# Will this change to a Trainium2 kernel pass its check?

The kernel runs 3 model parts in a row (ditl, santa, persimmon) on the 8 cores of one Trainium2 chip. It is written with Tile and Bass and kept as a source tree under src/, which a build step joins into one file. The check builds it, runs it in the instruction-level simulator with the race detector on, and compares the outputs with a reference. The source before the change passes.

## The change

~~~diff
--- a/src/persimmon/layer.py
+++ b/src/persimmon/layer.py
@@ -47,14 +47,17 @@
 def maxima(env):
     softmax.maxima(env, env.persimmon)
 def exponents(env):
-    return lambda s, t: softmax.exponents(env, env.persimmon, s) if t == 0 else None
+    m = env.persimmon
+    def step(s, t):
+        if t == 0:
+            softmax.exponents(env, m, s)
+            softmax.spread(env, m, s)
+        if t == 2:
+            values.sums(env, m, s)
+    return step
 def weigh(env):
-    softmax.spread(env, env.persimmon)
-    def step(s, t):
-        m = env.persimmon
-        for f in ((values.sums, values.first), (values.rest,), (values.mixes,))[t]:
-            f(env, m, s)
-    return step
+    m, steps = env.persimmon, (values.groups, values.mixes)
+    return lambda s, t: steps[t](env, m, s) if t < 2 else None
 def mix(env, cc, slot):
     exchange.gather(cc, slot, env.persimmon.mixes[:], env.persimmon.mix[:], "R p k t -> S p R k t")
 def output(env, slot):
--- a/src/persimmon/softmax.py
+++ b/src/persimmon/softmax.py
@@ -17,13 +17,13 @@
 def exponents(env, m, s):
     s.act.up(env.nc.scalar.activation(m.p9[:], m.e9[:], ACT.Exp, scale=cfg.SCALE))
     s.free(s.act, m.p9, m.e9)
-def spread(env, m):
+def spread(env, m, s):
     nc, c = env.nc, env.consts
-    with section(env, "c_spread") as s:
-        wide = m.p9[:, :, 0:8].unsqueeze(3).broadcast_to([128, 24, 8, 8])
-        for half in range(2):
-            g = slice(12 * half, 12 * half + 12)
-            s.dve.up(nc.vector.tensor_tensor(out=m.px[:, g, 0:8, :], in0=wide[:, g], in1=c.eight[:].unsqueeze(1).unsqueeze(1).broadcast_to([128, 12, 8, 8]), op=MUL))
-        s.dve.up(nc.vector.tensor_tensor(out=m.px[:, :, 8, :], in0=m.p9[:, :, 8:9].broadcast_to([128, 24, 8]), in1=c.first8[:].unsqueeze(1).broadcast_to([128, 24, 8]), op=MUL))
-        s.free(s.dve, m.p9, m.px, c.eight, c.first8)
+    nc.vector.wait_ge(s.act.sem, s.act.n)
+    wide = m.p9[:, :, 0:8].unsqueeze(3).broadcast_to([128, 24, 8, 8])
+    for half in range(2):
+        g = slice(12 * half, 12 * half + 12)
+        s.dve.up(nc.vector.tensor_tensor(out=m.px[:, g, 0:8, :], in0=wide[:, g], in1=c.eight[:].unsqueeze(1).unsqueeze(1).broadcast_to([128, 12, 8, 8]), op=MUL))
+    s.dve.up(nc.vector.tensor_tensor(out=m.px[:, :, 8, :], in0=m.p9[:, :, 8:9].broadcast_to([128, 24, 8]), in1=c.first8[:].unsqueeze(1).broadcast_to([128, 24, 8]), op=MUL))
+    s.free(s.dve, m.p9, m.px, c.eight, c.first8)
 
--- a/src/persimmon/values.py
+++ b/src/persimmon/values.py
@@ -1,6 +1,7 @@
 from src.common.types import ADD, BF16, MUL
 def sums(env, m, s):
     nc, c, a = env.nc, env.consts, env.arena
+    nc.tensor.wait_ge(s.dve.sem, s.dve.n)
     ps, turned = a.bank(0), a.bank(2).bitcast(BF16)[0:64, 0:192]
     for h in range(4):
         nc.tensor.transpose(turned[:, 48 * h : 48 * h + 48], m.v[:, h, :], c.ident[0:48, 0:48])
@@ -15,7 +16,8 @@
     by_head = lambda ap: ap.rearrange("p (h b) -> p b h", h=4)
     by_pair = lambda ap: ap.rearrange("p (b h) -> p b h", h=4)
     s.dve.up(nc.vector.tensor_tensor(out=by_pair(m.vp[:]), in0=by_head(turned), in1=by_pair(m.vp[:]), op=MUL))
-    s.free(s.pe, m.v, c.ident, c.ones)
+    s.free(s.pe, m.v, m.px, c.ident, c.ones)
+    s.free(s.dve, m.rec, m.vp, *a.banks(0, 2))
 def part(env, m, s, j):
     nc, o, v = env.nc, env.arena.bank(1), env.stream.get(f"c_v{j}")
     for g in range(8 * j, 8 * j + 8):
@@ -24,11 +26,9 @@
             last = nc.tensor.matmul(o[:, 16 * g : 16 * g + 16], v[:, g % 8, i * 128 : (i + 1) * 128], rhs, start=i == 0, stop=i == 3)
     s.pe.up(last)
     s.free(s.pe, v, m.px, env.arena.psum[1])
-def first(env, m, s):
-    part(env, m, s, 0)
-def rest(env, m, s):
+def groups(env, m, s):
     nc, o = env.nc, env.arena.bank(1)
-    for j in (1, 2):
+    for j in range(3):
         part(env, m, s, j)
     nc.vector.wait_ge(s.pe.sem, s.pe.n)
     for rows in (slice(0, 64), slice(64, 128)):
--- a/src/santa/ffn.py
+++ b/src/santa/ffn.py
@@ -10,7 +10,7 @@
 def tokens(m, g):
     return (m.h2s1a, m.h2s1b) if g else (m.h2s0,)
 def weights(env, n, k):
-    return env.stream.get(f"b_up{n // 2}")[:, k, n % 2 * 128 : n % 2 * 128 + 128]
+    return env.stream.get(f"b_up{n // 4 * 2 + k // 8}")[:, k % 8, n % 4 * 128 : n % 4 * 128 + 128]
 def up_first(env, m, bias):
     nc, a = env.nc, env.arena
     with section(env, "b_up1", 0) as s:
@@ -46,7 +46,7 @@
         if g == 0 and part == 3:
             nc.scalar.preload_act_table(ACT.Exp)
         env.stream.go(nc.tensor)
-        s.free(s.pe, *tokens(m, g), env.stream.get(f"b_up{part}"))
+        s.free(s.pe, *tokens(m, g), *(env.stream.get(f"b_up{part // 2 * 2 + i}") for i in range(2)))
         s.free(s.act, getattr(m, f"hid{g}{part}"), m.cols)
 def down(env, m, g, nb, i, between=None):
     nc, a, hids = env.nc, env.arena, [getattr(m, f"hid{g}{i}") for i in range(4)]
--- a/src/santa/layer.py
+++ b/src/santa/layer.py
@@ -110,7 +110,6 @@
         ffn.up(env, m, 0, 0, env.b_up)
         stream.pause()
         ditl.store(env, 4)
-        persimmon.load_values(env, (1,))
         env.later += add_up(env, (1, 5), 1, (0, 2), 1, 6)
 def block_0(env):
     tc, m, c, stream = env.tc, env.santa, env.persimmon, env.stream
@@ -118,7 +117,7 @@
         ffn.up(env, m, 0, 1, env.b_up)
         stream.pause()
         ditl.store(env, 5)
-        persimmon.load_values(env, (0, 2))
+        persimmon.load_values(env, range(3))
         env.later += add_up(env, (2, 6), 1, (1, 3), 0, 7)
         ffn.up(env, m, 0, 2, env.b_up, persimmon.level(env))
         stream.pause()
@@ -142,17 +141,16 @@
         down(env, cc, 1, 0, 1, 2, persimmon.exponents(env))
         sends = add_up(env, (4,), 0, (0,), 2, 4)
         sends += add_up(env, (5,), 0, (2,), 2, 5)
-        down(env, cc, 2, 0, 3, 3, persimmon.weigh(env), lambda env: exchange.to_core_0(env, cc, *sends))
-        persimmon.mix(env, cc, 3)
+        down(env, cc, 2, 0, 3, 3, persimmon.weigh(env), lambda env: (exchange.to_core_0(env, cc, *sends), persimmon.mix(env, cc, 3)))
         store(env, 0, 0)
         store(env, 0, 2)
         one = add_up(env, (6,), 0, (1,), 2, 4)
-        warm.up(env, 10, 2, 0)
+        last = persimmon.output(env, 7)
+        warm.up(env, 8, 2, 0)
         three = add_up(env, (8,), 0, (3,), 1, 5, go=True)
-        last = persimmon.output(env, 7)
-        exchange.to_core_0(env, cc, *one, *three, last)
+        exchange.to_core_0(env, cc, *one, last, *three)
         store(env, 0, 1)
+        persimmon.finish(env)
         stream.close()
         store(env, 0, 3)
-        persimmon.finish(env)
 
--- a/src/santa/weights.py
+++ b/src/santa/weights.py
@@ -7,7 +7,8 @@
     env.stream.load("b_o", [128, 2, 2048], lambda t: [(t[:], tiled(env.ins["santa_w_o"], 0, 2))], slot=7)
 def up(env, js):
     for j in js:
-        env.stream.load(f"b_up{j}", [128, 16, 256], lambda t, j=j: [(t[:], tiled(env.ins["santa_w_up"], 0, 16, (256 * j, 256 * j + 256)))], slot=j)
+        cols = (512 * (j // 2), 512 * (j // 2) + 512)
+        env.stream.load(f"b_up{j}", [128, 8, 512], lambda t, j=j, cols=cols: [(t[:], tiled(env.ins["santa_w_up"], 8 * (j % 2), 8, cols))], slot=j)
 def down(env, js):
     for j in js:
         env.stream.load(f"b_down{j}", [128, 2, 2048], lambda t, j=j: [(t[:], tiled(env.ins["santa_w_down"], 2 * j, 2))], slot=4 + j)
~~~

## Review

The change moves the persimmon softmax spread and value sums into other steps, splits the b_up weight tiles by rows, and reorders sends at the end of src/santa/layer.py. What do block_0 and the last collective hold before the change, and in what order do the stream pauses, loads of values and sends stand?

~~~text
$ cat -n src/santa/layer.py | sed -n '80,158p'
80	        ffn.up(env, m, 1, 2, env.b_up, two.level)
81	        env.stream.pause()
82	        with section(env, "b_ln2c", 1) as s:
83	            two.turn(s, gains)
84	        exchange.gather(cc, 3, m.h2s0[:], m.h20[:], "R p k i -> S p R k i")
85	        ffn.up(env, m, 1, 3, env.b_up)
86	        env.stream.pause()
87	        out.add_bias(env, m, 0, 4)
88	def down(env, cc, slot, g, nb, i, between=None, then=None):
89	    m = env.santa
90	    part = ffn.down(env, m, g, nb, i, between)
91	    if then:
92	        then(env)
93	    exchange.scatter(cc, slot, getattr(m, f"z{nb}")[:], part[:], "R (S i) t f -> S (R i) t f", i=16)
94	    env.stream.sent(part)
95	def add_up(env, slots, g, nbs, which, b, go=False):
96	    ys = ffn.add_up(env, env.santa, g, nbs, which, b, env.persimmon.work if g else None, go)
97	    return [(slot, [env.y1[g][nb][r] for r in range(8)], y, env.y1[g][nb]) for slot, nb, y in zip(slots, nbs, ys)]
98	def store(env, g, nb):
99	    cols = slice(nb * 512, (nb + 1) * 512)
100	    with exchange.on_core_0(env):
101	        env.nc.sync.dma_start(out=env.outs[1][384 * g : 384 * g + 384, cols].rearrange("(r i) f -> r i f", i=48), in_=env.y1[g][nb])
102	def block_1(env):
103	    tc, m, stream = env.tc, env.santa, env.stream
104	    with tc.collective(replica_groups=ALL, shared_outs=[m.z0[:], m.z1[:], m.z2[:], m.z3[:]], sems=4) as cc:
105	        for i, nb in enumerate(out.ORDER):
106	            down(env, cc, i, 1, nb, i)
107	            ditl.store(env, i)
108	            if i:
109	                persimmon.load_projection(env, i - 1)
110	        ffn.up(env, m, 0, 0, env.b_up)
111	        stream.pause()
112	        ditl.store(env, 4)
113	        persimmon.load_values(env, (1,))
114	        env.later += add_up(env, (1, 5), 1, (0, 2), 1, 6)
115	def block_0(env):
116	    tc, m, c, stream = env.tc, env.santa, env.persimmon, env.stream
117	    with tc.collective(replica_groups=ALL, shared_outs=[c.hp[:], c.hs[:], c.xr[:], env.y1[1][:, :, :, :], m.z0[:]], sems=8) as cc:
118	        ffn.up(env, m, 0, 1, env.b_up)
119	        stream.pause()
120	        ditl.store(env, 5)
121	        persimmon.load_values(env, (0, 2))
122	        env.later += add_up(env, (2, 6), 1, (1, 3), 0, 7)
123	        ffn.up(env, m, 0, 2, env.b_up, persimmon.level(env))
124	        stream.pause()
125	        persimmon.norm(env)
126	        persimmon.share(env, cc, 0, 7)
127	        exchange.to_core_0(env, cc, *env.later)
128	        ffn.up(env, m, 0, 3, env.b_up)
129	        stream.pause()
130	        store(env, 1, 0)
131	        store(env, 1, 2)
132	        stream.behind(c.h, c.hp)
133	        persimmon.load_output(env)
134	        down(env, cc, 3, 0, 0, 0, persimmon.project(env), persimmon.rotate)
135	        persimmon.share_rows(env, cc, 4)
136	        store(env, 1, 1)
137	        store(env, 1, 3)
138	    landing = [m.z1[:], m.z2[:], m.z3[:], c.mixes[:], c.ys[:], env.y1[0][:, :, :, :]]
139	    with tc.collective(replica_groups=ALL, shared_outs=landing, sems=9) as cc:
140	        down(env, cc, 0, 0, 2, 1, persimmon.score(env))
141	        persimmon.maxima(env)
142	        down(env, cc, 1, 0, 1, 2, persimmon.exponents(env))
143	        sends = add_up(env, (4,), 0, (0,), 2, 4)
144	        sends += add_up(env, (5,), 0, (2,), 2, 5)
145	        down(env, cc, 2, 0, 3, 3, persimmon.weigh(env), lambda env: exchange.to_core_0(env, cc, *sends))
146	        persimmon.mix(env, cc, 3)
147	        store(env, 0, 0)
148	        store(env, 0, 2)
149	        one = add_up(env, (6,), 0, (1,), 2, 4)
150	        warm.up(env, 10, 2, 0)
151	        three = add_up(env, (8,), 0, (3,), 1, 5, go=True)
152	        last = persimmon.output(env, 7)
153	        exchange.to_core_0(env, cc, *one, *three, last)
154	        store(env, 0, 1)
155	        stream.close()
156	        store(env, 0, 3)
157	        persimmon.finish(env)
~~~

Lines 80 to 128 of src/santa/layer.py showed calls of ffn.up. How does src/santa/ffn.py walk the b_up tiles, and where does it free each of them, compared with the changed index n // 4 * 2 + k // 8?

~~~text
$ cat -n src/santa/ffn.py | sed -n '1,80p'
1	from src.common.groups import Groups
2	from src.common.section import section
3	from src.common.types import ACT, ADD
4	from src.santa import config as cfg
5	FIRST, SECOND = [*range(0, 5), *range(8, 13)], [*range(5, 8), *range(13, 16)]
6	def moving(m, g, k):
7	    if not g:
8	        return m.h2s0[:, :, k, :]
9	    return m.h2s1a[:, :, FIRST.index(k), :] if k in FIRST else m.h2s1b[:, :, SECOND.index(k), :]
10	def tokens(m, g):
11	    return (m.h2s1a, m.h2s1b) if g else (m.h2s0,)
12	def weights(env, n, k):
13	    return env.stream.get(f"b_up{n // 2}")[:, k, n % 2 * 128 : n % 2 * 128 + 128]
14	def up_first(env, m, bias):
15	    nc, a = env.nc, env.arena
16	    with section(env, "b_up1", 0) as s:
17	        for ks in (FIRST, SECOND):
18	            for n in range(4):
19	                for k in ks:
20	                    last = nc.tensor.matmul(a.bank(4 + n)[:, 0:384], weights(env, n, k), moving(m, 1, k), start=k == FIRST[0], stop=k == SECOND[-1])
21	                if ks is SECOND:
22	                    nc.scalar.wait_ge(s.pe.sem, s.pe.up(last))
23	                    s.act.up(gelu(env, m, s, 1, n, a.bank(4 + n), bias))
24	                    s.free(s.act, *a.banks(4 + n))
25	                    if n % 2:
26	                        s.free(s.act, getattr(m, f"hid1{n // 2}"))
27	        env.stream.go(nc.tensor)
28	        s.free(s.pe, m.h2s1a, m.h2s1b, *(env.stream.get(f"b_up{j}") for j in range(2)))
29	        s.free(s.act, m.cols)
30	def gelu(env, m, s, g, n, bank, bias):
31	    out = getattr(m, f"hid{g}{n // 2}")[:, n % 2, :].rearrange("p (t s i) -> p s t i", t=3, s=8)
32	    return env.nc.scalar.activation(out, bank[:, 0:384].rearrange("p (s t i) -> p s t i", s=8, t=3), ACT.Gelu_apprx_tanh, bias=m.cols[:, bias + n : bias + n + 1])
33	def up(env, m, g, part, bias, between=None):
34	    nc, a = env.nc, env.arena
35	    with section(env, f"b_up{g}{part}", part % 2) as s:
36	        groups = Groups(env, s, (4, 5))
37	        for n in (2 * part, 2 * part + 1):
38	            def matmuls(bank):
39	                for k in range(cfg.KT):
40	                    last = nc.tensor.matmul(bank[:, 0:384], weights(env, n, k), moving(m, g, k), start=k == 0, stop=k == cfg.KT - 1)
41	                return last
42	            groups.run(matmuls, (nc.scalar, s.act, lambda bank: [gelu(env, m, s, g, n, bank, bias)]))
43	            s.free(s.act, a.psum[4 + n % 2])
44	            if between and n % 2 == 0:
45	                between(s)
46	        if g == 0 and part == 3:
47	            nc.scalar.preload_act_table(ACT.Exp)
48	        env.stream.go(nc.tensor)
49	        s.free(s.pe, *tokens(m, g), env.stream.get(f"b_up{part}"))
50	        s.free(s.act, getattr(m, f"hid{g}{part}"), m.cols)
51	def down(env, m, g, nb, i, between=None):
52	    nc, a, hids = env.nc, env.arena, [getattr(m, f"hid{g}{i}") for i in range(4)]
53	    part = getattr(m, f"part{g}{nb % (4, 3)[g]}")
54	    ws = [env.stream.get(f"b_down{j}") for j in range(4)]
55	    with section(env, f"b_down{g}{nb}", i % 2) as s:
56	        groups = Groups(env, s, (6, 7) if i % 2 == 0 else (7, 6))
57	        for t in range(3):
58	            def matmuls(bank):
59	                for k in range(cfg.HID):
60	                    last = nc.tensor.matmul(bank, hids[k // 2][:, k % 2, t * 128 : (t + 1) * 128], ws[k // 2][:, k % 2, nb * 512 : (nb + 1) * 512], start=k == 0, stop=k == cfg.HID - 1)
61	                return last
62	            groups.run(matmuls, (nc.scalar, s.act, lambda bank: [nc.scalar.copy(part[:, t, :], bank)]))
63	            s.free(s.act, a.psum[groups.banks[t % 2]])
64	            out = s.act.n
65	            if between:
66	                between(s, t)
67	        env.stream.go(nc.tensor)
68	        s.free(s.pe, *hids, *ws)
69	        s.free(s.act, part, at=out)
70	    return part
71	def add_up(env, m, g, nbs, which, b, stats=None, go=False):
72	    nc, a, pair = env.nc, env.arena, nbs[0] % 2
73	    fold, ps, cols = env.consts.fold[:].rearrange("p t f -> p (t f)"), a.bank(b), slice(512 * pair, 512 * pair + 512)
74	    zs, y, x1 = [getattr(m, f"z{nb}") for nb in nbs], (m.ya, m.yb)[pair] if g else getattr(m, f"yo{nbs[0]}"), (m.x10, m.x11)[g]
75	    rows = slice(0, 128) if len(nbs) == 2 else slice(64 * (nbs[0] // 2), 64 * (nbs[0] // 2) + 64)
76	    with section(env, f"b_sum{g}{nbs[0]}", which) as s:
77	        if len(nbs) == 2:
78	            nc.tensor.matmul(ps, m.zeros[:], env.consts.blocks[0:1].rearrange("p b f -> p (b f)"), start=True, stop=False, skip_group_check=True)
79	        for t in range(3):
80	            f = fold[:, 48 * t : min(48 * t + 64, 144)]
~~~

Lines 28 and 49 of src/santa/ffn.py free the b_up tiles. Where are tiled, section and its free defined?

~~~text
$ grep -rnE 'def tiled|def section|def free|def up\(|class Section|class Counter|def on_core_0|def to_core_0|def gather|def scatter|def settle|def broadcast' src
src/ditl/weights.py:12:def up(env, js):
src/ditl/ffn.py:8:def up(env, m):
src/ditl/qkv.py:71:def free(env, m, s, xs, banks):
src/common/warm.py:11:def up(env, n, bank, which=0):
src/common/section.py:6:    def up(self, inst, by=1):
src/common/section.py:10:class Section:
src/common/section.py:15:    def free(self, count, *tensors, at=None):
src/common/section.py:18:def section(env, name, which=0):
src/common/weights.py:1:def tiled(w, first, n, cols=None):
src/common/weights.py:4:def broadcast(vector, n, rows=128):
src/common/exchange.py:12:def gather(cc, slot, dst, src, pattern, wait=True, acquire=None):
src/common/exchange.py:15:def scatter(cc, slot, dst, src, pattern, wait=True, acquire=None, **sizes):
src/common/exchange.py:18:def settle(env, source):
src/common/exchange.py:23:def to_core_0(env, cc, *sends):
src/common/exchange.py:42:def on_core_0(env):
src/santa/weights.py:8:def up(env, js):
src/santa/ffn.py:33:def up(env, m, g, part, bias, between=None):
src/santa/out.py:35:    def free(self, s):
~~~

The diff changes exponents and weigh in src/persimmon/layer.py, and moves the call of finish ahead of stream.close. What does src/persimmon/layer.py hold for load_values, mix, output and finish before the change?

~~~text
$ cat -n src/persimmon/layer.py | sed -n '1,80p'
1	from src.common import consts, exchange
2	from src.persimmon import keys, ln, out, plan, prepare, proj, scores, softmax, values, weights
3	from src.persimmon import rotate as turns
4	def load(env):
5	    m = env.persimmon = env.arena.table("c", plan.TABLE)
6	    prepare.load(env, m)
7	def coefficients(env):
8	    for t in (env.santa.ya, env.santa.yb, env.persimmon.work):
9	        env.nc.gpsimd.memset(t[:], 1.0)
10	    prepare.coefficients(env, env.persimmon)
11	    consts.ready_pool(env)
12	def turn_keys(env, ns, which):
13	    keys.turn(env, env.persimmon, ns, which)
14	def load_projection(env, i):
15	    weights.projection(env, i)
16	def load_values(env, js):
17	    weights.values(env, js)
18	def load_output(env):
19	    weights.out(env)
20	def level(env):
21	    m = env.santa
22	    return lambda s: ln.level(env, env.persimmon, s, (m.ya, m.yb), m.pairs32)
23	def norm(env):
24	    ln.run(env, env.persimmon)
25	def share(env, cc, slot, slot2):
26	    m = env.persimmon
27	    exchange.scatter(cc, slot, m.hp[:], m.h[:].rearrange("p k t -> p (k t)"), "R (S i) f -> S (R i) f", i=16)
28	    exchange.gather(cc, slot2, m.hs[:].rearrange("p k t -> p (k t)"), m.hp[112:128, :], "R i f -> S (R i) f")
29	def share_rows(env, cc, slot):
30	    m, ys = env.persimmon, (env.santa.ya, env.santa.yb)
31	    exchange.from_core_7(env, cc, slot, m.xr[:], lambda r: ys[r // 2 % 2][64 * (r // 4) : 64 * (r // 4) + 48, (r % 2) * 256 : (r % 2 + 1) * 256])
32	    out.base(env, m)
33	def project(env):
34	    return lambda s, t: proj.run(env, env.persimmon, s) if t == 0 else None
35	def rotate(env):
36	    turns.run(env, env.persimmon)
37	def score(env):
38	    placed = []
39	    def step(s, t):
40	        if t == 0:
41	            placed.append(turns.place(env, env.persimmon, s))
42	        if t == 1:
43	            placed.pop()()
44	        for j in ((), (0,), (1, 2))[t]:
45	            scores.part(env, env.persimmon, s, j)
46	    return step
47	def maxima(env):
48	    softmax.maxima(env, env.persimmon)
49	def exponents(env):
50	    return lambda s, t: softmax.exponents(env, env.persimmon, s) if t == 0 else None
51	def weigh(env):
52	    softmax.spread(env, env.persimmon)
53	    def step(s, t):
54	        m = env.persimmon
55	        for f in ((values.sums, values.first), (values.rest,), (values.mixes,))[t]:
56	            f(env, m, s)
57	    return step
58	def mix(env, cc, slot):
59	    exchange.gather(cc, slot, env.persimmon.mixes[:], env.persimmon.mix[:], "R p k t -> S p R k t")
60	def output(env, slot):
61	    m = env.persimmon
62	    out.run(env, m)
63	    return slot, [m.ys[:, r, :] for r in range(8)], m.y[:], m.ys[:]
64	def finish(env):
65	    with exchange.on_core_0(env):
66	        env.nc.sync.dma_start(out=env.outs[2][:, :], in_=env.persimmon.ys[:].rearrange("p r f -> p (r f)"))
~~~

The diff moves values.sums into the section of the step exponents and merges first and rest into groups. Which tiles and banks do sums, part, rest and mixes of src/persimmon/values.py read, write, wait for and free before the change?

~~~text
$ cat -n src/persimmon/values.py | sed -n '1,70p'
1	from src.common.types import ADD, BF16, MUL
2	def sums(env, m, s):
3	    nc, c, a = env.nc, env.consts, env.arena
4	    ps, turned = a.bank(0), a.bank(2).bitcast(BF16)[0:64, 0:192]
5	    for h in range(4):
6	        nc.tensor.transpose(turned[:, 48 * h : 48 * h + 48], m.v[:, h, :], c.ident[0:48, 0:48])
7	    for i in range(9):
8	        nc.tensor.matmul(ps[:, 0:192].rearrange("p (g n) -> p g n", n=8), c.ones[:], m.px[:, :, i, :], start=i == 0, stop=i == 8)
9	    last = nc.tensor.matmul(ps[:, 192:384].rearrange("p (g n) -> p g n", n=8), c.ones[:], m.px[:, :, 8, :], start=False, stop=True, skip_group_check=True)
10	    nc.vector.wait_ge(s.pe.sem, s.pe.up(last))
11	    n = s.dve.up(nc.vector.reciprocal(m.rec[:], ps[:, 0:192]))
12	    nc.vector.wait_ge(s.dve.sem, n)
13	    n = s.dve.up(nc.vector.tensor_tensor(out=m.vp[:], in0=ps[0:64, 192:384], in1=m.rec[0:64], op=MUL))
14	    nc.vector.wait_ge(s.dve.sem, n)
15	    by_head = lambda ap: ap.rearrange("p (h b) -> p b h", h=4)
16	    by_pair = lambda ap: ap.rearrange("p (b h) -> p b h", h=4)
17	    s.dve.up(nc.vector.tensor_tensor(out=by_pair(m.vp[:]), in0=by_head(turned), in1=by_pair(m.vp[:]), op=MUL))
18	    s.free(s.pe, m.v, c.ident, c.ones)
19	def part(env, m, s, j):
20	    nc, o, v = env.nc, env.arena.bank(1), env.stream.get(f"c_v{j}")
21	    for g in range(8 * j, 8 * j + 8):
22	        for i in range(4):
23	            rhs = m.px[:, g, 2 * i : 2 * i + 2, :].rearrange("p k n -> p (k n)")
24	            last = nc.tensor.matmul(o[:, 16 * g : 16 * g + 16], v[:, g % 8, i * 128 : (i + 1) * 128], rhs, start=i == 0, stop=i == 3)
25	    s.pe.up(last)
26	    s.free(s.pe, v, m.px, env.arena.psum[1])
27	def first(env, m, s):
28	    part(env, m, s, 0)
29	def rest(env, m, s):
30	    nc, o = env.nc, env.arena.bank(1)
31	    for j in (1, 2):
32	        part(env, m, s, j)
33	    nc.vector.wait_ge(s.pe.sem, s.pe.n)
34	    for rows in (slice(0, 64), slice(64, 128)):
35	        src = o[rows, 0:384].rearrange("p (g k n) -> p g k n", k=2, n=8)[:, :, rows.start // 64, :]
36	        s.dve.up(nc.vector.tensor_tensor(out=m.u[rows].rearrange("p (g n) -> p g n", n=8), in0=src, in1=m.rec[rows].rearrange("p (g n) -> p g n", n=8), op=MUL))
37	    nc.vector.wait_ge(s.dve.sem, s.dve.n)
38	    s.dve.up(nc.vector.tensor_tensor(out=m.u[0:64], in0=m.u[0:64], in1=m.vp[:], op=ADD))
39	    s.free(s.dve, m.rec, m.vp, *env.arena.banks(0))
40	def mixes(env, m, s):
41	    nc, c, out = env.nc, env.consts, env.arena.bank(3)[:, 0:96]
42	    nc.tensor.wait_ge(s.dve.sem, s.dve.n)
43	    for pair in range(2):
44	        for h in range(2):
45	            at = 2 * pair + h
46	            last = nc.tensor.matmul(out[64 * h : 64 * h + 64, 48 * pair : 48 * pair + 48], c.stack[:], m.u[:, at:192:4], start=True, stop=True)
47	    nc.scalar.wait_ge(s.pe.sem, s.pe.up(last))
48	    s.act.up(nc.scalar.copy(m.mix[:].rearrange("p r b -> p (r b)"), out))
49	    s.free(s.pe, m.u, c.stack)
50	    s.free(s.act, m.mix, *env.arena.banks(2))
~~~

The diff turns spread from a section of its own into a step with a wait on s.act. Which tiles do maxima, exponents and spread of src/persimmon/softmax.py touch, and on which engines?

~~~text
$ cat -n src/persimmon/softmax.py | sed -n '1,40p'
1	from src.common.section import section
2	from src.common.types import ACT, AX, MAX, MUL, SUB
3	from src.persimmon import config as cfg
4	def maxima(env, m):
5	    nc = env.nc
6	    near, turned, best, back = (m.small[:, i, :] for i in range(4))
7	    dve = lambda s, inst: nc.vector.wait_ge(s.dve.sem, s.dve.up(inst))
8	    with section(env, "c_softmax") as s:
9	        s.dve.up(nc.vector.memset(near[:, 24:32], 0.0))
10	        dve(s, nc.vector.tensor_reduce(out=near[:, 0:24], in_=m.s9[:], axis=AX, op=MAX))
11	        dve(s, nc.vector.transpose(turned, near))
12	        dve(s, nc.vector.tensor_reduce(out=best[:, 0:2], in_=turned.rearrange("p (n s) -> p n s", n=2), axis=AX, op=MAX))
13	        dve(s, nc.vector.tensor_copy(turned.rearrange("p (n s) -> p n s", n=2), best[:, 0:2].unsqueeze(2).broadcast_to([128, 2, 16])))
14	        dve(s, nc.vector.transpose(back, turned))
15	        s.dve.up(nc.vector.tensor_tensor(out=m.e9[:], in0=m.s9[:], in1=back[:, 0:24].unsqueeze(2).broadcast_to([128, 24, 9]), op=SUB))
16	        s.free(s.dve, m.s9, m.small, m.e9)
17	def exponents(env, m, s):
18	    s.act.up(env.nc.scalar.activation(m.p9[:], m.e9[:], ACT.Exp, scale=cfg.SCALE))
19	    s.free(s.act, m.p9, m.e9)
20	def spread(env, m):
21	    nc, c = env.nc, env.consts
22	    with section(env, "c_spread") as s:
23	        wide = m.p9[:, :, 0:8].unsqueeze(3).broadcast_to([128, 24, 8, 8])
24	        for half in range(2):
25	            g = slice(12 * half, 12 * half + 12)
26	            s.dve.up(nc.vector.tensor_tensor(out=m.px[:, g, 0:8, :], in0=wide[:, g], in1=c.eight[:].unsqueeze(1).unsqueeze(1).broadcast_to([128, 12, 8, 8]), op=MUL))
27	        s.dve.up(nc.vector.tensor_tensor(out=m.px[:, :, 8, :], in0=m.p9[:, :, 8:9].broadcast_to([128, 24, 8]), in1=c.first8[:].unsqueeze(1).broadcast_to([128, 24, 8]), op=MUL))
28	        s.free(s.dve, m.p9, m.px, c.eight, c.first8)
~~~

The grep pointed to src/common/section.py lines 6 to 18. How does a section count and declare a freed tile, and does a tile freed by two engines carry both counts?

~~~text
$ cat -n src/common/section.py | sed -n '1,60p'
1	from contextlib import contextmanager
2	ENGINES = ("pe", "act", "dve", "pool", "sp")
3	class Count:
4	    def __init__(self, sem):
5	        self.sem, self.n = sem, 0
6	    def up(self, inst, by=1):
7	        inst.then_inc(self.sem, by)
8	        self.n += by
9	        return self.n
10	class Section:
11	    def __init__(self, sems, done):
12	        self.done = done
13	        for name, sem in zip(ENGINES, sems):
14	            setattr(self, name, Count(sem))
15	    def free(self, count, *tensors, at=None):
16	        self.done.setdefault((count.sem, count.n if at is None else at), []).extend(t[:] for t in tensors)
17	@contextmanager
18	def section(env, name, which=0):
19	    done = {}
20	    s = Section(env.sems[which], done)
21	    with env.tc.tile_critical(name=name, done=done):
22	        yield s
23	        for e in ENGINES:
24	            c = getattr(s, e)
25	            if c.n:
26	                done.setdefault((c.sem, c.n), [])
~~~

The grep pointed to src/common/weights.py line 1 for tiled. Is the row for partition p and index k of the form n * p + k or k * 128 + p, so that a split by k stays consistent?

~~~text
$ cat -n src/common/weights.py | sed -n '1,12p'
1	def tiled(w, first, n, cols=None):
2	    part = w[first * 128 : (first + n) * 128, :] if cols is None else w[first * 128 : (first + n) * 128, cols[0] : cols[1]]
3	    return part.rearrange("(k p) c -> p k c", p=128)
4	def broadcast(vector, n, rows=128):
5	    return vector[:].unsqueeze(0).broadcast_to([rows, n])
~~~

The grep pointed to src/common/exchange.py lines 12 to 42. How do gather, settle and to_core_0 wait and acquire, and on which engine and slots do they run?

~~~text
$ cat -n src/common/exchange.py | sed -n '1,70p'
1	from contextlib import contextmanager
2	from concourse import mybir
3	from concourse.replica_groups import get_cc_xor_peer_info
4	from src.common.types import CORES
5	class Due:
6	    total = {}
7	def _land(cc, slot, inc, wait, acquire, sources=()):
8	    key = (id(cc), slot)
9	    Due.total[key] = Due.total.get(key, 0) + inc
10	    if wait:
11	        cc.wait_inc(cc.sems[slot], Due.total.pop(key), acquire=acquire if isinstance(acquire, list) else [acquire], acquire_for_writing=list(sources))
12	def gather(cc, slot, dst, src, pattern, wait=True, acquire=None):
13	    inc = cc.remote_dma_broadcast_einops(dst, src, remote_sem=cc.sems[slot], repeat=pattern)
14	    _land(cc, slot, inc, wait, dst if acquire is None else acquire)
15	def scatter(cc, slot, dst, src, pattern, wait=True, acquire=None, **sizes):
16	    inc = cc.remote_dma_broadcast_einops(dst, src, remote_sem=cc.sems[slot], rearrange=pattern, sizes=sizes or None)
17	    _land(cc, slot, inc, wait, dst if acquire is None else acquire)
18	def settle(env, source):
19	    pool = env.nc.gpsimd
20	    with env.tc.tile_critical(name="settle", done={(env.settled, 1): [source[:]]}):
21	        pool.clobber_nop([pool.lower_ap(source[:])])
22	        pool.nop().then_inc(env.settled, 1)
23	def to_core_0(env, cc, *sends):
24	    for arm in env.tc.SwitchCoreId([mybir.EngineType.Pool], n=128):
25	        rank = arm.logical % CORES
26	        peers = [get_cc_xor_peer_info(arm.logical - rank + r, r, node_id_4=arm.node_id_4) for r in range(CORES)]
27	        to = peers[rank]
28	        for slot, dst, src, whole in sends:
29	            cc.remote_dma(dst[rank], src, remote_sem=cc.sems[slot], pid=to.peer_pid, routing_id=to.peer_routing_id, dma_engine_mask=to.peer_dma_mask)
30	            if rank == 0:
31	                cc.wait_inc(cc.sems[slot], sum(p.peer_dma_mask.bit_count() for p in peers), acquire=[whole])
32	def from_core_7(env, cc, slot, dst, src):
33	    for arm in env.tc.SwitchCoreId([mybir.EngineType.Pool], n=128):
34	        rank = arm.logical % CORES
35	        peers = [get_cc_xor_peer_info(arm.logical - rank + 7, 7 ^ r, node_id_4=arm.node_id_4) for r in range(CORES)]
36	        far = peers[0].peer_dma_mask
37	        for r, to in enumerate(peers if rank == 7 else ()):
38	            mask = far if to.peer_dma_mask == far else to.peer_dma_mask ^ far
39	            cc.remote_dma(dst, src(r), remote_sem=cc.sems[slot], pid=to.peer_pid, routing_id=to.peer_routing_id, dma_engine_mask=mask)
40	        cc.wait_inc(cc.sems[slot], far.bit_count(), acquire=[dst])
41	@contextmanager
42	def on_core_0(env):
43	    with env.tc.If(env.pid == 0):
44	        yield
~~~

The files printed so far name plan.TABLE for persimmon. At which addresses do the tiles p9, px, v, rec, vp, u, mix and the others of the table "c" lie?

~~~text
$ grep -rnE . src/persimmon/plan.py
1:from src.common.types import BF16, F32, KB
2:A = 4 * KB
3:T = A + 196 * KB
4:TABLE = {
5:    "xn": ([128, 1024], BF16, A + 34 * KB),
6:    "h": ([128, 16, 48], BF16, A + 38 * KB),
7:    "hs": ([128, 16, 48], BF16, A + 40 * KB),
8:    "hp": ([128, 768], BF16, A + 41 * KB + 512),
9:    "t": ([128, 768], F32, A),
10:    "qkv": ([48, 2, 4, 64], F32, A),
11:    "qd": ([48, 4, 2, 64], BF16, A + 3 * KB),
12:    "v": ([48, 4, 64], BF16, A + 39 * KB + 512),
13:    "rot": ([48, 2, 4, 64], F32, A + 26 * KB),
14:    "t2": ([48, 2, 4, 64], F32, A + 10 * KB),
15:    "sel": ([128, 192, 8], F32, A + 40 * KB),
16:    "px": ([128, 24, 9, 8], BF16, A + 46 * KB),
17:    "rec": ([128, 192], F32, A + 50 * KB),
18:    "u": ([128, 192], BF16, A + 51 * KB),
19:    "vp": ([64, 192], F32, A + 34 * KB),
20:    "mixes": ([128, 8, 2, 48], BF16, A + 36 * KB + 512),
21:    "ys": ([48, 8, 256], BF16, A + 20 * KB),
22:    "bias": ([48, 3, 256], BF16, T),
23:    "base": ([48, 256], F32, T + 1536),
24:    "xr": ([48, 256], BF16, T + 2560),
25:    "bo": ([48, 256], BF16, T + 3072),
26:    "y": ([48, 256], BF16, T + 2560),
27:    "qm": ([128, 24, 2, 8], BF16, T + 4096),
28:    "s9": ([128, 24, 9], F32, T + 4864),
29:    "p9": ([128, 24, 9], BF16, T + 5728),
30:    "e9": ([128, 24, 9], F32, A + 34 * KB + 768),
31:    "small": ([128, 4, 32], F32, A + 35 * KB + 608),
32:    "mix": ([128, 2, 48], BF16, A + 9 * KB + 256),
33:    "gb": ([128, 2, 16], BF16, A + 9 * KB + 448),
34:    "gains": ([48, 2, 64], BF16, A + 9 * KB + 512),
35:    "angle": ([48, 2, 16], BF16, A + 9 * KB + 768),
36:    "cf": ([48, 2, 64], F32, T + 3584),
37:    "sf": ([48, 2, 32], F32, A + 8 * KB + 512),
38:    "work": ([128, 32], F32, A + 8 * KB + 768),
39:    "power": ([128, 2], F32, T + 6912 + 160),
40:    "ss": ([48, 24], F32, A + 9 * KB),
(42 lines in all)
~~~

Lines 42 and 62 of src/santa/ffn.py run matmul groups through Groups, which line 1 imports from src/common/groups.py. Which counts do its waits use, and do the up calls added by spread and sums in the same section shift them?

~~~text
$ cat -n src/common/groups.py | sed -n '1,40p'
1	class Groups:
2	    def __init__(self, env, s, banks):
3	        self.env, self.s, self.banks, self.at = env, s, banks, 0
4	        self.freed = {b: None for b in banks}
5	    def run(self, matmuls, *outs):
6	        b = self.banks[self.at % len(self.banks)]
7	        self.at += 1
8	        for count, n in self.freed[b] or ():
9	            self.env.nc.tensor.wait_ge(count.sem, n)
10	        bank = self.env.arena.bank(b)
11	        n = self.s.pe.up(matmuls(bank))
12	        self.freed[b] = []
13	        for engine, count, f in outs:
14	            engine.wait_ge(self.s.pe.sem, n)
15	            for inst in f(bank):
16	                count.up(inst)
17	            self.freed[b].append((count, count.n))
18	        return bank
~~~

The diff keeps slots js for b_up and merges the loads of c_v. At which slots do the loads of src/persimmon/weights.py land?

~~~text
$ grep -rnE . src/persimmon/weights.py
1:def keys(env, js):
2:    w = env.ins["persimmon_k_past"].rearrange("b h s d -> (b h s d)").rearrange("(g p f) -> p g f", p=128, f=512)
3:    for j in js:
4:        env.stream.load(f"c_k{j}", [128, 8, 512], lambda t, j=j: [(t[:], w[:, 8 * j : 8 * j + 8, :])], slot=12 + j)
5:def values(env, js):
6:    w = env.ins["persimmon_v_past"].rearrange("b h s d -> (b h s d)").rearrange("(g p f) -> p g f", p=128, f=512)
7:    for j in js:
8:        env.stream.load(f"c_v{j}", [128, 8, 512], lambda t, j=j: [(t[:], w[:, 8 * j : 8 * j + 8, :])], slot=(8, 0, 1)[j])
9:def projection(env, i):
10:    n = "qkv"[i]
11:    env.stream.load(f"c_w{n}", [128, 16, 256], lambda t: [(t[:], env.ins[f"persimmon_w_{n}"].rearrange("(p k) c -> p k c", k=16))], slot=9 + i)
12:def out(env):
13:    env.stream.load("c_o", [128, 16, 256], lambda t: [(t[:], env.ins["persimmon_w_o"].rearrange("(k p) c -> p k c", p=128))], slot=2)
~~~

The lines leave no hazard found to fire: b_up indexing, px, rec, vp, banks and sends each have an order.

## Verdict

1. The change splits b_up by rows, delays c_v1, moves spread and sums into b_down01, and sends mixes and ys earlier.
2. b_up: tiled makes row k * 128 + p, so tile n // 4 * 2 + k // 8 with k % 8 and column n % 4 * 128 names the same weights. Parts 0 and 1 read both of slots 0 and 1; up frees both, and c_v1 and c_v2 now load after the pause of part 1. c_o in slot 2 follows part 3.
3. p9, px: DVE waits for s.act.n, which includes Exp; PE waits for s.dve.n before sums. px is freed by DVE and PE, so part waits in b_down03.
4. rec, vp and the PSUM of banks 0 and 2 are freed at the last DVE count of sums; groups and mixes follow it. vp ends at A + 34 KB + 768, where e9 begins; px ends before rec at A + 50 KB.
5. Counts: Groups uses running counts, and part is freed at out, taken before between.
6. Stream: the goes keep their order among themselves, and pauses do not move.
7. Pool: every core runs to_core_0, then mix, then scatter; slots 3, 6, 7, 8 stay distinct. finish follows the wait on ys. The heaviest risk, px and PSUM across sections, comes out ordered. The remote-DMA library was not read; that risk is weighed as small.

Forecast: passes.

## The check

~~~text
tile_stack_ditl_santa_persimmon.py: 50 modules, 2057 lines
Relative error of output 0 in the simulator: 2.409e-03
Relative error of output 1 in the simulator: 4.862e-03
Relative error of output 2 in the simulator: 5.117e-03
1 passed
~~~

## What the pass rests on

The check passed, with relative errors of 2.409e-03, 4.862e-03 and 5.117e-03 for the three outputs. The wait at the head of sums stands between the DVE writes of px and the PE reads of px. Which lines of the changed src/persimmon/values.py surround that wait?

~~~text
$ cat -n src/persimmon/values.py | sed -n '1,48p'
1	from src.common.types import ADD, BF16, MUL
2	def sums(env, m, s):
3	    nc, c, a = env.nc, env.consts, env.arena
4	    nc.tensor.wait_ge(s.dve.sem, s.dve.n)
5	    ps, turned = a.bank(0), a.bank(2).bitcast(BF16)[0:64, 0:192]
6	    for h in range(4):
7	        nc.tensor.transpose(turned[:, 48 * h : 48 * h + 48], m.v[:, h, :], c.ident[0:48, 0:48])
8	    for i in range(9):
9	        nc.tensor.matmul(ps[:, 0:192].rearrange("p (g n) -> p g n", n=8), c.ones[:], m.px[:, :, i, :], start=i == 0, stop=i == 8)
10	    last = nc.tensor.matmul(ps[:, 192:384].rearrange("p (g n) -> p g n", n=8), c.ones[:], m.px[:, :, 8, :], start=False, stop=True, skip_group_check=True)
11	    nc.vector.wait_ge(s.pe.sem, s.pe.up(last))
12	    n = s.dve.up(nc.vector.reciprocal(m.rec[:], ps[:, 0:192]))
13	    nc.vector.wait_ge(s.dve.sem, n)
14	    n = s.dve.up(nc.vector.tensor_tensor(out=m.vp[:], in0=ps[0:64, 192:384], in1=m.rec[0:64], op=MUL))
15	    nc.vector.wait_ge(s.dve.sem, n)
16	    by_head = lambda ap: ap.rearrange("p (h b) -> p b h", h=4)
17	    by_pair = lambda ap: ap.rearrange("p (b h) -> p b h", h=4)
18	    s.dve.up(nc.vector.tensor_tensor(out=by_pair(m.vp[:]), in0=by_head(turned), in1=by_pair(m.vp[:]), op=MUL))
19	    s.free(s.pe, m.v, m.px, c.ident, c.ones)
20	    s.free(s.dve, m.rec, m.vp, *a.banks(0, 2))
21	def part(env, m, s, j):
22	    nc, o, v = env.nc, env.arena.bank(1), env.stream.get(f"c_v{j}")
23	    for g in range(8 * j, 8 * j + 8):
24	        for i in range(4):
25	            rhs = m.px[:, g, 2 * i : 2 * i + 2, :].rearrange("p k n -> p (k n)")
26	            last = nc.tensor.matmul(o[:, 16 * g : 16 * g + 16], v[:, g % 8, i * 128 : (i + 1) * 128], rhs, start=i == 0, stop=i == 3)
27	    s.pe.up(last)
28	    s.free(s.pe, v, m.px, env.arena.psum[1])
29	def groups(env, m, s):
30	    nc, o = env.nc, env.arena.bank(1)
31	    for j in range(3):
32	        part(env, m, s, j)
33	    nc.vector.wait_ge(s.pe.sem, s.pe.n)
34	    for rows in (slice(0, 64), slice(64, 128)):
35	        src = o[rows, 0:384].rearrange("p (g k n) -> p g k n", k=2, n=8)[:, :, rows.start // 64, :]
36	        s.dve.up(nc.vector.tensor_tensor(out=m.u[rows].rearrange("p (g n) -> p g n", n=8), in0=src, in1=m.rec[rows].rearrange("p (g n) -> p g n", n=8), op=MUL))
37	    nc.vector.wait_ge(s.dve.sem, s.dve.n)
38	    s.dve.up(nc.vector.tensor_tensor(out=m.u[0:64], in0=m.u[0:64], in1=m.vp[:], op=ADD))
39	    s.free(s.dve, m.rec, m.vp, *env.arena.banks(0))
40	def mixes(env, m, s):
41	    nc, c, out = env.nc, env.consts, env.arena.bank(3)[:, 0:96]
42	    nc.tensor.wait_ge(s.dve.sem, s.dve.n)
43	    for pair in range(2):
44	        for h in range(2):
45	            at = 2 * pair + h
46	            last = nc.tensor.matmul(out[64 * h : 64 * h + 64, 48 * pair : 48 * pair + 48], c.stack[:], m.u[:, at:192:4], start=True, stop=True)
47	    nc.scalar.wait_ge(s.pe.sem, s.pe.up(last))
48	    s.act.up(nc.scalar.copy(m.mix[:].rearrange("p r b -> p (r b)"), out))
~~~

The doc page 02-tile.md says that the kernel itself has to order the instructions of one section body against each other. Which lines of lib/concourse hold the race detector named RaceCondition?

~~~text
$ grep -rnE 'RaceCondition|race_detect|detect_race' lib/concourse
(library or docs, not printed)
~~~

The changed src/persimmon/values.py holds the wait at line 4, ahead of the px reads at lines 9 and 10; the library grep pointed to lib/concourse/race_detector.pyi line 41 for RaceCondition, without showing what it compares. Without line 4, does anything else order these PE reads behind the DVE writes of spread?

The wait in sums on s.dve.n replaces the order that Tile gave between the separate section c_spread and the value section. Now spread and sums share the section b_down01, and the order among the instructions of that one body is left to the kernel. Line 4 of src/persimmon/values.py guards the PE matmuls that read m.px against the three DVE writes of m.px in spread. The PE wait in Groups covers the ACT copy of step 0, not these writes. Without line 4 the kernel should build, and the race detector should report PE reads of c_px that nothing orders behind DVE.

~~~diff
--- a/src/persimmon/values.py
+++ b/src/persimmon/values.py
@@ -1,7 +1,6 @@
 from src.common.types import ADD, BF16, MUL
 def sums(env, m, s):
     nc, c, a = env.nc, env.consts, env.arena
-    nc.tensor.wait_ge(s.dve.sem, s.dve.n)
     ps, turned = a.bank(0), a.bank(2).bitcast(BF16)[0:64, 0:192]
     for h in range(4):
         nc.tensor.transpose(turned[:, 48 * h : 48 * h + 48], m.v[:, h, :], c.ident[0:48, 0:48])
~~~

The build should pass and the run should stop with a data race: likely RaceCondition on c_px, a PE matmul of sums at lines 9 or 10 of src/persimmon/values.py reading against a DVE write of spread.

~~~text
tile_stack_ditl_santa_persimmon.py: 50 modules, 2056 lines
E   concourse.bass_interp.WorkerRaceCondition: Worker process crashed during simulation: 1 (exit code 1), 2 (exit code 1), 3 (exit code 1), 4 (exit code 1), 5 (exit code 1), 6 (exit code 1), 7 (exit code 1), 8 (exit code 1)
E   Worker 1 raised bass_rust.RaceCondition: Single-core race (core 0)
E   READ(timed_kernel/c_px_2162) without proper synchronization with prior op WRITE(timed_kernel/c_px_2162) which is DVE instruction #327, but this READ is only synchronized with DVE instructions through #319.
E   Prior Instruction I-5250 : DVE TensorTensor wait:S[collective_7_88]>=32 out=[dt.bfloat16@timed_kernel/c_px_2162_set:[[1728, 128], [72, 12], [1, 64]]] in=[dt.bfloat16@timed_kernel/c_p9_2175_set:[[216, 128], [9, 12], [1, 8], [0, 8]], dt.float32@timed_kernel/const_eight_194_set:[[8, 128], [0, 12], [0, 8], [1, 8]]] op=AluOpType.mult  update:S[dve0]++1 layer=timed_kernel
E   Current Instruction I-5278 :  PE Matmult out=[dt.float32@pair0_set:[[1024, 128], [1, 192]]] in=[dt.bfloat16@timed_kernel/c_px_2162_set:[[1728, 128], [72, 24], [1, 8]], dt.bfloat16@timed_kernel/const_ones_185_set:[[128, 128], [1, 128]]] start_tensor_calc=True stop_tensor_calc=False tile_size=(128, 128) tile_position=(0, 0)  layer=timed_kernel
E   Prior WRITE AP: PhysicalAccessPattern(ap=[[1728, 128], [72, 12], [1, 64]], offset=0, dtype=dt.bfloat16, dynamic_ap_info=None, memref='timed_kernel/c_px_2162', memsetref='timed_kernel/c_px_2162_set', shape_register=None, bass_ap=None)
E   Current READ AP: PhysicalAccessPattern(ap=[[1728, 128], [72, 24], [1, 8]], offset=0, dtype=dt.bfloat16, dynamic_ap_info=None, memref='timed_kernel/c_px_2162', memsetref='timed_kernel/c_px_2162_set', shape_register=None, bass_ap=None)
E   Shadow view of prior WRITE:2788
E   Shadow view of current READ:2797
E   Prior Instruction Traceback:
E     File "test_sim_stack_ditl_santa_persimmon.py", line 1161, in test_tile_stack_ditl_santa_persimmon
E       _rtest()
E     File "test_sim_stack_ditl_santa_persimmon.py", line 867, in test_tile_stack_ditl_santa_persimmon
E       _ret = tile_stack_ditl_santa_persimmon_kernel(tc, ins, outs)
E     File "src/main.py:24, in tile_stack_ditl_santa_persimmon_kernel
E       schedule__run(env)
E     File "src/schedule.py:10, in schedule__run
E       santa_layer__block_0(env)
E     File "src/santa/layer.py:141, in santa_layer__block_0
E       santa_layer__down(env, cc, 1, 0, 1, 2, persimmon_layer__exponents(env))
E     File "src/santa/layer.py:90, in santa_layer__down
E       part = santa_ffn__down(env, m, g, nb, i, between)
E     File "src/santa/ffn.py:66, in santa_ffn__down
E       between(s, t)
E     File "src/persimmon/layer.py:54, in step
E       persimmon_softmax__spread(env, m, s)
E     File "src/persimmon/softmax.py:26, in persimmon_softmax__spread
E       s.dve.up(nc.vector.tensor_tensor(out=m.px[:, g, 0:8, :], in0=wide[:, g], in1=c.eight[:].unsqueeze(1).unsqueeze(1).broadcast_to([128, 12, 8, 8]), op=common_types__MUL))
E   Current Instruction Traceback:
E     File "test_sim_stack_ditl_santa_persimmon.py", line 1161, in test_tile_stack_ditl_santa_persimmon
E       _rtest()
E     File "test_sim_stack_ditl_santa_persimmon.py", line 867, in test_tile_stack_ditl_santa_persimmon
E       _ret = tile_stack_ditl_santa_persimmon_kernel(tc, ins, outs)
E     File "src/main.py:24, in tile_stack_ditl_santa_persimmon_kernel
E       schedule__run(env)
E     File "src/schedule.py:10, in schedule__run
E       santa_layer__block_0(env)
E     File "src/santa/layer.py:141, in santa_layer__block_0
E       santa_layer__down(env, cc, 1, 0, 1, 2, persimmon_layer__exponents(env))
E     File "src/santa/layer.py:90, in santa_layer__down
...
E     File "src/persimmon/values.py:8, in persimmon_values__sums
E       nc.tensor.matmul(ps[:, 0:192].rearrange("p (g n) -> p g n", n=8), c.ones[:], m.px[:, :, i, :], start=i == 0, stop=i == 8)
E   caused by RuntimeError: in instruction I-5278: OpDebugInfo(OpDebugInfoData { op_name: None, tensorizer_id: None, filename: Some("tile_stack_ditl_santa_persimmon.py"), lineno: Some(1248), bass_funcname: Some("persimmon_values__sums"), kernel_name: Some("test_tile_stack_ditl_santa_persimmon:timed_kernel"), 
E   (The other workers' errors are in this exception's `raised`, and on stderr.)
1 failed
~~~

## Why

In the changed kernel, spread in src/persimmon/softmax.py and sums in src/persimmon/values.py share the section b_down01. DVE writes m.px there, and PE matmuls of sums read it at lines 9 and 10 of values.py. The wait at line 4 on s.dve.n orders those reads. Without it the kernel built, and the run ended in RaceCondition on c_px: a PE matmul of sums against a DVE write of spread. This isolates that one wait; no run isolates the ACT wait in spread, the b_up split or the reordered sends. In these runs, the PE reads of px in sums held where the DVE writes were ordered before them, by a separate section c_spread that freed px on DVE's count or by a wait inside the shared section, and raced where neither stood.

Read before the verdict: src/santa/layer.py:80-158, src/santa/ffn.py:1-80, src/persimmon/layer.py:1-80, src/persimmon/values.py:1-70, src/persimmon/softmax.py:1-40, src/common/section.py:1-60, src/common/weights.py:1-12, src/common/exchange.py:1-70, src/common/groups.py:1-40.
